# Will this change to a Trainium2 kernel pass its check?

The kernel runs 3 model parts in a row (opt350, modernb, gemma1b) on the 8 cores of one Trainium2 chip. It is written with Tile and Bass and kept as a source tree under src/, which a build step joins into one file. The check builds it, runs it in the instruction-level simulator with the race detector on, and compares the outputs with a reference. The source before the change passes.

## The change

~~~diff
--- a/src/common/lanes.py
+++ b/src/common/lanes.py
@@ -7,7 +7,7 @@
     time: float
 FLIGHT = 7
 FLIGHT_MAIN = 9
-FLIGHTS = {"o_mix0": 5.0, "o_gather0": 7.0, "o_mix1": 7.0, "o_ffn0": 7.0, "o_gather1": 8.0, "m_keys0": 9.0, "o_ffn1": 7.0, "m_ffnf": 6.0, "g_qkv": 6.0, "m_share": 6.0, "g_swap": 7.0}
+FLIGHTS = {"o_mix0": 5.0, "o_gather0": 7.0, "o_mix1": 7.0, "o_ffn0": 7.0, "o_gather1": 8.0, "m_keys0": 9.0, "o_ffn1": 7.0, "m_ffnf": 6.0, "g_qkv": 6.0, "m_share": 6.0, "g_swap": 6.0}
 SOON = -0.5
 WARM_MOST = 6
 LEAD = 1.5
@@ -48,7 +48,7 @@
                 if key in kw:
                     self.meter.arena.was_read(kw[key].tensor.name)
             if self.name != "gpsimd" and self.meter.section is None:
-                self.meter.last_made = made
+                self.meter.last_of[self.meter.arena.lane] = made
                 if self.name == "tensor":
                     self.meter.last_pe = made
             return made
@@ -58,7 +58,7 @@
         self.real, self.arena = nc, arena
         self.busy = dict.fromkeys(("tensor", "vector", "scalar", "gpsimd"), 0.0)
         self.engines = {name: Engine(self, name, getattr(nc, name)) for name in self.busy}
-        self.ready, self.last, self.last_pe, self.last_made, self.section = 0.0, None, None, None, None
+        self.ready, self.last, self.last_pe, self.last_of, self.section = 0.0, None, None, {}, None
     def __getattr__(self, name):
         return self.engines[name] if name in self.engines else getattr(self.real, name)
     def spend(self, engine, us):
--- a/src/common/stream.py
+++ b/src/common/stream.py
@@ -36,7 +36,7 @@
         arena = self.ctx.arena
         for name in self.behind.get(exchange, "").split():
             here, arena.now = arena.now, arena.phase_of[arena.bufs[name].born]
-            self.load(name, self.queue.pop(name)(), after=self.ctx.nc.last_made)
+            self.load(name, self.queue.pop(name)(), after=self.ctx.nc.last_of[arena.lane])
             arena.now = here
     def need(self, *names):
         assert not any(name in self.queue for name in names), f"{names} are needed before schedule.LOADS starts them"
--- a/src/gemma1b/attention.py
+++ b/src/gemma1b/attention.py
@@ -75,15 +75,5 @@
         if i % 6 == 5:
             yield FREE
     yield
-    m = A("g_m")
-    nc.vector.tensor_scalar(out=m[:], in0=out[:], scalar1=rec[:64], scalar2=None, op0=ALU.mult)
-    yield
-    ps = A.bank([128, 2, 64], BF16)
-    for c in range(2):
-        nc.tensor.transpose(ps[:, c], m[:, c * 128 : (c + 1) * 128], ctx.consts.ident[:64, :64])
-    yield
-    mixT = A.work("g_mixT", [128, HEADS, 2, SEQ], BF16, bufs=1)
-    nc.vector.tensor_copy(out=mixT[:], in_=ps[:].rearrange("p c (b j) -> p j c b", b=SEQ)[:, :HEADS])
-    ctx.g["mixT"] = mixT
-    yield
+    nc.vector.tensor_scalar(out=A("g_m")[:], in0=out[:], scalar1=rec[:64], scalar2=None, op0=ALU.mult)
 
--- a/src/gemma1b/ffn.py
+++ b/src/gemma1b/ffn.py
@@ -1,22 +1,29 @@
-from src.common.base import ALU, BF16
+from src.common.base import ACT, ALU, BF16
 from src.common.gelu import gelu_times, load_table
 from src.common.lanes import SENT
-from src.gemma1b.config import FC, FT, KC
+from src.gemma1b.config import FC, FT, HEADS, KC, SEQ, TOK
 from src.gemma1b.tiled import matmul_tiled, row_rstd, transposed, zero_bank
 def exchange_mix(ctx):
-    mixT, mixR = ctx.g["mixT"], ctx.arena("g_mixR")
-    stat = ctx.arena("g_mixS")
-    ctx.nc.real.gpsimd.memset(stat[:], 0.0)
+    m, mixR = ctx.arena("g_m"), ctx.arena("g_mixR")
+    for b in range(SEQ):
+        ctx.exchange.send("g_mix", mixR[32 * b : 32 * b + 32], m[32 * b : 32 * b + HEADS], gather="R j c -> S (R j) c")
+    ctx.exchange.arrive("g_mix")
+    ctx.nc.real.gpsimd.memset(ctx.arena("g_mixS")[:], 0.0)
     ctx.g["y"] = zero_bank(ctx)
-    ctx.exchange.send("g_mix", mixR[:].rearrange("p r k b -> p r (k b)"), mixT[:].rearrange("p j c b -> p (j c b)"), gather="R p f -> S p R f")
-    ctx.exchange.arrive("g_mix")
     yield SENT
 def project(ctx):
     yield ctx.stream.need("g_wo")
     nc, A = ctx.nc, ctx.arena
     mixR = A("g_mixR")
+    ps = A.bank([128, 2, 64], BF16)
+    for c in range(2):
+        nc.tensor.transpose(ps[:, c], mixR[:, c * 128 : (c + 1) * 128], ctx.consts.ident[:64, :64])
+    yield
     stat = A("g_mixS")
-    nc.vector.tensor_copy(out=stat[:, :, :16].rearrange("p k (r b) -> p k r b", b=2), in_=mixR[:].rearrange("p r k b -> p k r b"))
+    out = stat[:, :, :TOK].rearrange("p (j c) (r b) -> p c j r b", c=2, b=SEQ)
+    source = ps[:].rearrange("p c (b r j) -> p c j r b", b=SEQ, j=HEADS)
+    nc.vector.tensor_copy(out=out[:, 0], in_=source[:, 0])
+    nc.scalar.activation(out=out[:, 1], in_=source[:, 1], func=ACT.Copy)
     yield
     y, wo = ctx.g["y"], A("g_wo")
     matmul_tiled(ctx, y, lambda j, at, width: [(stat[:, k], wo[:, k, at : at + width]) for k in range(8)])
--- a/src/gemma1b/plan.py
+++ b/src/gemma1b/plan.py
@@ -14,7 +14,7 @@
     Buf("g_wgate", (128, KC, FH), BF16, "g_load_o", "g_up", over="g_k"),
     Buf("g_wo", (128, 8, D), BF16, "g_load_w", "g_proj"),
     Buf("g_wdown", (FC, 8, D), BF16, "g_load_d", "g_down", over="m_wq m_wk"),
-    Buf("g_wup", (128, KC, FH), BF16, "g_load_o", "g_up"),
+    Buf("g_wup", (128, KC, FH), BF16, "g_load_u", "g_up"),
     Buf("g_vectors", (6, 128), BF16, "o_load", "g_tables"),
     Buf("g_gain_rows", (4, D), BF16, "o_load", "g_tables"),
     Buf("g_p", (128, 1152), BF16, "g_scores", "g_mix"),
@@ -28,8 +28,8 @@
     Buf("g_vwide", (TOK, SEQ, 8, HD // 8), BF16, "g_in", "g_rope"),
     Buf("g_vn", (1, SEQ, HD), BF16, "g_in", "g_mix"),
     Buf("g_pT", (128, 9, 128), BF16, "g_mix", "g_mix"),
-    Buf("g_m", (64, HD), BF16, "g_mix", "g_mix"),
-    Buf("g_mixR", (128, 8, 8, 2), BF16, "switch", "g_proj"),
+    Buf("g_m", (64, HD), BF16, "g_mix", "g_swap"),
+    Buf("g_mixR", (64, HD), BF16, "switch", "g_proj"),
     Buf("g_mixS", (128, 8, 32), BF16, "g_swap", "g_proj"),
     Buf("g_gelu", (128, FT), F32, "g_up", "g_up"),
     Buf("g_hid", (128, FT), BF16, "g_up", "g_up"),
--- a/src/schedule.py
+++ b/src/schedule.py
@@ -31,7 +31,7 @@
     ("m_load_a", "o_proj0 o_gather0 o_ffn0", "o_xT1 gains0 windows o_qkv1 ropes o_attn1", ""),
     ("m_load_f g_load_k", "o_sum0 m_norm0 m_qkv0 m_keys0", "o_attn1b o_mix1 gains1 o_proj1 o_gather1", "g_tables"),
     ("g_load_w", "m_attnf m_projf m_ffnf m_sumf g_in", "o_ffn1 o_sum1", ""),
-    ("", "g_qkv g_rope", "room o_y00 switch", "g_keys"),
+    ("g_load_u", "g_qkv g_rope", "room o_y00 switch", "g_keys"),
     ("g_load_o", "g_scores g_mix", "m_norm1 m_qkv1 room2", ""),
     ("g_load_d", "g_swap g_proj", "m_keys1 o_y01", ""),
     ("", "g_up g_down g_out", "m_attn1 m_proj1 m_share m_ffn m_sum", "m_proj0"),
@@ -44,7 +44,7 @@
     "g_swap": "switch", "g_up": "m_qkv1", "m_attn1": "m_keys0", "m_proj0": "attended0",
     "m_share": "m_proj0",
 }
-FASTER = {"g_up": "m_attn1", "m_sum": "g_out", "o_sum0": "o_proj1"}
+FASTER = {"g_up": "m_attn1", "o_sum0": "o_proj1"}
 REQUIRES = {name: f"{NEEDS.get(name, '')} {FASTER.get(name, '')}" for name in {**NEEDS, **FASTER}}
 TURNS = {"o_ffn0": ("o_attn1b", "o_mix1")}
 LOADS = {
~~~

## Review

The diff moves the transpose from attention.py into project in src/gemma1b/ffn.py and sends g_m itself in exchange_mix. The first question is what the rest of ffn.py does around that hunk: which lines follow the copy into g_mixS, and how y from zero_bank is used before and after the new A.bank allocation.

~~~text
$ cat -n src/gemma1b/ffn.py | sed -n '1,70p'
1	from src.common.base import ALU, BF16
2	from src.common.gelu import gelu_times, load_table
3	from src.common.lanes import SENT
4	from src.gemma1b.config import FC, FT, KC
5	from src.gemma1b.tiled import matmul_tiled, row_rstd, transposed, zero_bank
6	def exchange_mix(ctx):
7	    mixT, mixR = ctx.g["mixT"], ctx.arena("g_mixR")
8	    stat = ctx.arena("g_mixS")
9	    ctx.nc.real.gpsimd.memset(stat[:], 0.0)
10	    ctx.g["y"] = zero_bank(ctx)
11	    ctx.exchange.send("g_mix", mixR[:].rearrange("p r k b -> p r (k b)"), mixT[:].rearrange("p j c b -> p (j c b)"), gather="R p f -> S p R f")
12	    ctx.exchange.arrive("g_mix")
13	    yield SENT
14	def project(ctx):
15	    yield ctx.stream.need("g_wo")
16	    nc, A = ctx.nc, ctx.arena
17	    mixR = A("g_mixR")
18	    stat = A("g_mixS")
19	    nc.vector.tensor_copy(out=stat[:, :, :16].rearrange("p k (r b) -> p k r b", b=2), in_=mixR[:].rearrange("p r k b -> p k r b"))
20	    yield
21	    y, wo = ctx.g["y"], A("g_wo")
22	    matmul_tiled(ctx, y, lambda j, at, width: [(stat[:, k], wo[:, k, at : at + width]) for k in range(8)])
23	    yield
24	    rstd = []
25	    yield from row_rstd(ctx, y[:], rstd)
26	    x4 = A("g_x4")
27	    nc.vector.scalar_tensor_tensor(out=y[:], in0=y[:], scalar=rstd[0], in1=ctx.g["g_a2"][:], op0=ALU.mult, op1=ALU.mult)
28	    nc.vector.tensor_tensor(out=x4[:], in0=y[:], in1=A("g_x")[:], op=ALU.add)
29	    yield
30	def up(ctx):
31	    yield ctx.stream.need("g_wgate", "g_wup")
32	    nc, A, x4, w = ctx.nc, ctx.arena, ctx.arena("g_x4"), [ctx.arena("g_wgate"), ctx.arena("g_wup")]
33	    rstd = []
34	    yield from row_rstd(ctx, x4[:], rstd)
35	    h, hT = A("g_h"), A("g_hT")
36	    nc.vector.scalar_tensor_tensor(out=h[:], in0=x4[:], scalar=rstd[0], in1=ctx.g["g_m"][:], op0=ALU.mult, op1=ALU.mult)
37	    yield
38	    yield from transposed(ctx, h, "g_hT")
39	    load_table(ctx)
40	    ps = A.bank([128, 2, FT])
41	    for n in range(2):
42	        for k in range(KC):
43	            for j in range(4):
44	                nc.tensor.matmul(out=ps[32 * j : 32 * j + 32, n], lhsT=hT[:, k], rhs=w[n][:, k, j * FT : (j + 1) * FT], start=k == 0, stop=k == KC - 1, tile_position=(0, 32 * j))
45	    g = A("g_gelu")
46	    hid = A("g_hid")
47	    gelu_times(ctx, hid[:], ps[:, 0], ps[:, 1], g[:])
48	    yield
49	    ctx.g["z"] = zero_bank(ctx)
50	    hidT = A("g_hidT")
51	    pst = A.bank([FC, 2, 128], BF16)
52	    for c in range(2):
53	        nc.tensor.transpose(pst[:, c], hid[:, c * FC : (c + 1) * FC], ctx.consts.ident[:])
54	    yield
55	    nc.vector.tensor_copy(out=hidT[:], in_=pst[:])
56	    yield
57	def down(ctx):
58	    yield ctx.stream.need("g_wdown")
59	    nc, A, w, hidT = ctx.nc, ctx.arena, ctx.arena("g_wdown"), ctx.arena("g_hidT")
60	    ps = ctx.g["z"]
61	    matmul_tiled(ctx, ps, lambda j, at, width: [(hidT[:, i % 2, 32 * (i // 2) : 32 * (i // 2) + 32], w[:, i, at : at + width]) for i in range(8)])
62	    yield
63	    nc.vector.tensor_copy(out=A("g_part")[:], in_=ps[:])
64	    yield
~~~

Lines 10 and 22 show y allocated in exchange_mix and first handed to matmul_tiled in project; the change allocates A.bank between them, inside project. Line 5 names src/gemma1b/tiled.py as the source of zero_bank and matmul_tiled. What does zero_bank write, on which engine, and which PSUM partitions and tile positions does matmul_tiled use on y with stat as the left operand?

~~~text
$ cat -n src/gemma1b/tiled.py | sed -n '1,60p'
1	from src.common.base import ACT, BF16, F32
2	from src.common.norms import rsqrt
3	from src.gemma1b.config import D, EPS, SPLIT, WIDE
4	def row_rstd(ctx, src, out):
5	    nc, A = ctx.nc, ctx.arena
6	    junk = A("g_junk")
7	    part = A.work("g_ss", [128, 1], F32)
8	    nc.scalar.activation(out=junk[:], in_=src, func=ACT.Square, accum_out=part[:])
9	    yield
10	    ps = A.bank([128, 1])
11	    nc.tensor.matmul(out=ps[:], lhsT=ctx.consts.same[32][:], rhs=part[:], start=True, stop=True)
12	    yield
13	    out.append(rsqrt(nc, A, ps[:], 128, EPS, scale=1.0 / D))
14	    yield
15	def transposed(ctx, h, name):
16	    nc, A = ctx.nc, ctx.arena
17	    hT = A(name)
18	    ps = A.bank([128, 3, 128], BF16)
19	    for c in range(3):
20	        nc.tensor.transpose(ps[:, c], h[:, c * 128 : (c + 1) * 128], ctx.consts.ident[:])
21	    yield
22	    nc.vector.tensor_copy(out=hT[:, 0:3], in_=ps[:, :, 0:32])
23	    rest = ps[:, 0:2, 32:128].rearrange("p c (j t) -> p j c t", t=32)
24	    nc.scalar.activation(out=hT[:, 3:9].rearrange("p (j c) t -> p j c t", c=2), in_=rest, func=ACT.Copy)
25	    yield
26	def zero_bank(ctx, shape=(128, WIDE)):
27	    ps = ctx.arena.bank(list(shape))
28	    ctx.nc.vector.memset(ps[:], 0.0)
29	    return ps
30	def matmul_tiled(ctx, ps, pairs_of):
31	    todo = [pairs_of(j, at, width) for j, (at, width) in enumerate(SPLIT)]
32	    n = len(todo[0])
33	    for i in range(n):
34	        for j, (_, width) in enumerate(SPLIT):
35	            lhsT, rhs = todo[j][i]
36	            out = ps[32 * j : 32 * j + lhsT_cols(lhsT), :width]
37	            ctx.nc.tensor.matmul(out=out, lhsT=lhsT, rhs=rhs, start=i == 0, stop=i == n - 1, tile_position=(0, 32 * j))
38	def lhsT_cols(ap):
39	    n = 1
40	    for size in ap.shape[1:]:
41	        n *= size
42	    return n
~~~

Line 27 takes y from arena.bank and line 28 clears it on vector; matmul_tiled writes y from line 37, so y stays live from exchange_mix past the new bank of project. The next lines to read are those behind ctx.arena.bank, A.work and arena.lane in the diff. Does src/common/arena.py rotate banks per lane, and how deep is the rotation?

~~~text
$ cat -n src/common/arena.py | sed -n '60,139p'
60	            order, best, top = new, placed, height
61	    assert top <= limit, f"the plan needs {top} bytes of a partition, {limit} are there; live in each phase: {used}"
62	    offsets = {b.name: o for b, o in best}
63	    for over, below in glued.items():
64	        for q, next_one in zip(below, below[1:]):
65	            offsets[next_one.name] = offsets[q.name] + q.bytes
66	        offsets |= {b.name: offsets[below[0].name] + b.at for b in every if b.over == over}
67	    return offsets, top
68	class Arena:
69	    def __init__(self, tc, bufs, phase_of):
70	        self.tc = tc
71	        self.bufs = {b.name: b for b in bufs}
72	        self.offsets, self.top = place(bufs, phase_of)
73	        self.phase_of, self.now, self.lane = phase_of, 0, "main"
74	        self.tiles, self.consts, self.turns, self.traced = {}, {}, {}, set()
75	        self.bank_turn, self.unread, self.held, self.bank_count = 0, set(), set(), {}
76	        self.before = {b.name: [q.name for q in bufs if self.shares(b, q) and phase_of[q.dies] <= phase_of[b.born] and q.dies != b.born] for b in bufs}
77	    def shares(self, b, q):
78	        at, to = self.offsets[b.name], self.offsets[q.name]
79	        return b is not q and at < to + q.bytes and to < at + b.bytes
80	    def can_make(self, name):
81	        return all(self.bufs[q].dies in self.traced for q in self.before[name])
82	    def can_start(self, stage):
83	        return all(self.can_make(b.name) for b in self.bufs.values() if b.born == stage and b.name not in self.tiles)
84	    def blockers(self, stage):
85	        return {b.name: [q for q in self.before[b.name] if self.bufs[q].dies not in self.traced] for b in self.bufs.values() if b.born == stage and not self.can_make(b.name)}
86	    def open(self, stack):
87	        tc = self.tc
88	        self.pool = stack.enter_context(tc.tile_pool(name="plan", bufs=1))
89	        self.small = stack.enter_context(tc.tile_pool(name="work", bufs=2))
90	        self.banks = stack.enter_context(tc.tile_pool(name="banks", bufs=1, space=bass.MemoryType.PSUM))
91	    def __call__(self, name):
92	        b = self.bufs[name]
93	        lo, hi = self.phase_of[b.born], self.phase_of[b.dies]
94	        assert lo <= self.now <= hi, f"{name} lives in phases {lo}..{hi} ({b.born}..{b.dies}), used in {self.now}"
95	        if name not in self.tiles:
96	            busy = [q for q in self.before[name] if self.bufs[q].dies not in self.traced]
97	            assert not busy, f"{name} lies on bytes of {busy}, which are still in use"
98	            self.tiles[name] = self.pool.tile(list(b.shape), b.dtype, name=name, offset=self.offsets[name])
99	        return self.tiles[name]
100	    def slot(self, name):
101	        n = self.turns[name] = self.turns.get(name, -1) + 1
102	        t = self(name)
103	        return t[:, n % t.shape[1]]
104	    def work(self, name, shape, dtype, bufs=2):
105	        name = f"{name}_{self.lane}"
106	        return self.small.tile(list(shape), dtype, name=name, tag=name, bufs=bufs)
107	    def const(self, value):
108	        if value not in self.consts:
109	            t = self.consts[value] = self.small.tile([128, 1], F32, name=f"const{len(self.consts)}", bufs=1)
110	            self.tc.nc.gpsimd.memset(t[:], value)
111	        return self.consts[value]
112	    def bank(self, shape, dtype=F32, tag="any"):
113	        tag = {
114	            ("fast", "any"): "fast", ("fast", "mix"): "fast", ("fast", "x2"): "turn",
115	            ("main", "any"): "main", ("main", "x2"): "mix", ("side", "any"): "main", ("side", "x2"): "main",
116	        }.get((self.lane, tag), tag)
117	        if tag not in ("main", "borrowed"):
118	            at = {"fast": 4 + self.turns.get("fast", 0), "turn": 6, "mix": 7}[tag]
119	            if tag == "fast":
120	                self.turns["fast"] = 5 - at
121	            return self.bank_at(at, shape, dtype)
122	        return self.bank_at(self.take(1), shape, dtype)
123	    def next_bank(self, count=1):
124	        turns = [(self.bank_turn + k) % MAIN_BANKS for k in range(MAIN_BANKS)]
125	        free = lambda at: at % count == 0 and not {at, at + count - 1} & (self.unread | self.held)
126	        return next(filter(free, turns), None)
127	    def take(self, count):
128	        at = self.next_bank(count)
129	        assert at is not None, f"no bank is free: {self.unread} are not read yet, {self.held} are held"
130	        self.bank_turn = (at + count) % MAIN_BANKS
131	        self.unread |= {at, at + count - 1}
132	        self.bank_count[at] = count
133	        return at
134	    def idle_bank(self):
135	        at = self.next_bank()
136	        return None if at is None else self.bank_at(at, [128, BANK_F32], F32)
137	    def bank_pair(self):
138	        return self.bank_at(self.take(2), [128, 2 * BANK_F32], F32)
139	    def was_read(self, name):
~~~

Lines 113 to 133 show that main takes banks through take, which skips banks marked unread or held; where was_read clears is not yet shown. Hazards so far: two sends against one arrive on g_mix, g_m overwritten while sent, a load's after pointing wrong, banks. Where are send, arrive and last_of defined and used?

~~~text
$ grep -rnE 'def send|def arrive|exchange\.(send|arrive)|last_of|last_made|was_read|\.section|arena\.lane|\.lane =|FASTER|REQUIRES|FLIGHTS|g_swap|g_wup|g_load_u' src
src/opt350/proj.py:8:    ctx.exchange.send(f"o_mix{b.i}", out, in_, scatter="R p (S t) -> S p R t", sizes=dict(S=8))
src/opt350/proj.py:9:    ctx.exchange.arrive(f"o_mix{b.i}")
src/opt350/proj.py:38:        ctx.exchange.send(f"o_x1{i}{at}", A(name)[:], x1T[:, piece], gather="R p k t -> S p R k t")
src/opt350/proj.py:39:        ctx.exchange.arrive(f"o_x1{i}{at}")
src/opt350/finish.py:24:def send_y0(ctx, b):
src/opt350/ffn.py:35:        ctx.exchange.send(f"o_part{b.i}", partR[:, g], part[:], scatter="R (S r) c -> S (R r) c", sizes=dict(S=8))
src/opt350/ffn.py:36:    ctx.exchange.arrive(f"o_part{b.i}")
src/gemma1b/plan.py:17:    Buf("g_wup", (128, KC, FH), BF16, "g_load_o", "g_up"),
src/gemma1b/plan.py:33:    Buf("g_mixS", (128, 8, 32), BF16, "g_swap", "g_proj"),
src/gemma1b/ffn.py:11:    ctx.exchange.send("g_mix", mixR[:].rearrange("p r k b -> p r (k b)"), mixT[:].rearrange("p j c b -> p (j c b)"), gather="R p f -> S p R f")
src/gemma1b/ffn.py:12:    ctx.exchange.arrive("g_mix")
src/gemma1b/ffn.py:31:    yield ctx.stream.need("g_wgate", "g_wup")
src/gemma1b/ffn.py:32:    nc, A, x4, w = ctx.nc, ctx.arena, ctx.arena("g_x4"), [ctx.arena("g_wgate"), ctx.arena("g_wup")]
src/gemma1b/load.py:23:        ("g_v", lambda: keys(ctx, "v")), whole("g_wgate", "w_gate"), whole("g_wo", "w_o"), whole("g_wdown", "w_down", FC), whole("g_wup", "w_up"),
src/gemma1b/qkv.py:34:    ctx.exchange.send("g_qkv", A("g_rows")[:], cols[:], scatter="R (S b) c -> S (R b) c", sizes=dict(S=8))
src/gemma1b/qkv.py:35:    ctx.exchange.arrive("g_qkv")
src/modernb/finish.py:5:def send_y1(ctx, s):
src/modernb/ffn.py:55:    ctx.exchange.send("m_partf", A("m_partRf")[:], A("m_partf")[:], gather="R p c -> S p R c")
src/modernb/ffn.py:56:    ctx.exchange.arrive("m_partf")
src/modernb/ffn.py:69:        ctx.exchange.send("m_share", A(f"m_h2R{s.name}")[:], A(f"m_h2T{s.name}")[:], gather="R p k t -> S p R k t")
src/modernb/ffn.py:70:    ctx.exchange.arrive("m_share")
src/modernb/ffn.py:91:    ctx.exchange.send("m_part", A("m_partR")[:], part[:], scatter="R (S r) g c -> S (R r) g c", sizes=dict(S=8))
src/modernb/ffn.py:92:    ctx.exchange.arrive("m_part")
src/modernb/keys.py:2:def send_fast_rows(ctx):
src/modernb/keys.py:10:    ctx.exchange.send("m_keys0", A("m_yall")[:], out[:], gather="R v c -> S (R v) c")
src/modernb/keys.py:12:def send_values(ctx, s):
src/modernb/keys.py:13:    A, send, v = ctx.arena, ctx.exchange.send, ctx.arena(f"m_v{s.name}")
src/modernb/keys.py:22:    ctx.exchange.send(name, ctx.arena(f"m_all{s.name}")[:], flat, gather="R p f -> S p R f")
src/modernb/keys.py:23:    ctx.exchange.arrive(name)
src/schedule.py:6:from src.common.lanes import FLIGHTS, FREE, Lanes, Meter, ordered
src/schedule.py:36:    ("g_load_d", "g_swap g_proj", "m_keys1 o_y01", ""),
src/schedule.py:44:    "g_swap": "switch", "g_up": "m_qkv1", "m_attn1": "m_keys0", "m_proj0": "attended0",
src/schedule.py:47:FASTER = {"g_up": "m_attn1", "m_sum": "g_out", "o_sum0": "o_proj1"}
src/schedule.py:48:REQUIRES = {name: f"{NEEDS.get(name, '')} {FASTER.get(name, '')}" for name in {**NEEDS, **FASTER}}
src/schedule.py:52:    "m_keys0": "g_k", "m_partf": "g_v g_wo", "m_keys1": "g_wgate g_wdown g_wup",
src/schedule.py:89:        "g_swap": lambda: [g_ffn.exchange_mix(ctx)],
src/schedule.py:163:        ctx.lanes.run({"fast": [], "main": start, "side": []}, REQUIRES)
src/schedule.py:165:        ctx.lanes.ready["fast"] = START + FLIGHTS["o_mix0"]
src/schedule.py:166:        ctx.lanes.run({"fast": order(1), "main": main, "side": order(3)}, REQUIRES, TURNS)
src/common/arena.py:73:        self.phase_of, self.now, self.lane = phase_of, 0, "main"
(53 lines in all)
~~~

The grep places exchange_mix in stage g_swap at schedule.py line 89 and shows FASTER, REQUIRES and LOADS at lines 47 to 52; the definition of send is not among the printed lines, and last_of is new in the diff. The changed g_load_u and FASTER rows lie in this table. Which phases do the columns build, and which load follows which exchange?

~~~text
$ cat -n src/schedule.py | sed -n '18,97p'
18	from src.modernb import keys as m_keys
19	from src.modernb import load as m_load
20	from src.modernb import plan as m_plan
21	from src.modernb import qkv as m_qkv
22	from src.modernb import tables as m_tables
23	from src.modernb.config import FAST, SET0, SET1
24	from src.opt350 import attention, ffn, finish, load, proj, qkv
25	from src.opt350 import plan as opt_plan
26	from src.opt350.config import BLOCKS
27	B0, B1 = BLOCKS
28	PHASES = [
29	    ("o_load", "", "", ""),
30	    ("", "", "o_qkv0 o_attn0", ""),
31	    ("m_load_a", "o_proj0 o_gather0 o_ffn0", "o_xT1 gains0 windows o_qkv1 ropes o_attn1", ""),
32	    ("m_load_f g_load_k", "o_sum0 m_norm0 m_qkv0 m_keys0", "o_attn1b o_mix1 gains1 o_proj1 o_gather1", "g_tables"),
33	    ("g_load_w", "m_attnf m_projf m_ffnf m_sumf g_in", "o_ffn1 o_sum1", ""),
34	    ("", "g_qkv g_rope", "room o_y00 switch", "g_keys"),
35	    ("g_load_o", "g_scores g_mix", "m_norm1 m_qkv1 room2", ""),
36	    ("g_load_d", "g_swap g_proj", "m_keys1 o_y01", ""),
37	    ("", "g_up g_down g_out", "m_attn1 m_proj1 m_share m_ffn m_sum", "m_proj0"),
38	    ("", "", "m_out", ""),
39	]
40	PHASE_OF = {name: i for i, row in enumerate(PHASES) for names in row for name in names.split()}
41	NEEDS = {
42	    "o_gather0": "gains0", "m_norm0": "windows ropes", "o_y00": "m_ffnf", "g_scores": "g_keys", "switch": "m_ffnf o_ffn1",
43	    "g_qkv": "g_tables switch", "g_keys": "m_keys0", "m_keys1": "switch g_keys",
44	    "g_swap": "switch", "g_up": "m_qkv1", "m_attn1": "m_keys0", "m_proj0": "attended0",
45	    "m_share": "m_proj0",
46	}
47	FASTER = {"g_up": "m_attn1", "m_sum": "g_out", "o_sum0": "o_proj1"}
48	REQUIRES = {name: f"{NEEDS.get(name, '')} {FASTER.get(name, '')}" for name in {**NEEDS, **FASTER}}
49	TURNS = {"o_ffn0": ("o_attn1b", "o_mix1")}
50	LOADS = {
51	    "o_x100": "m_wq m_wk", "o_mix1": "m_wv", "o_part0": "m_wo", "o_x111": "m_wgate m_wup m_wdown g_wqkv",
52	    "m_keys0": "g_k", "m_partf": "g_v g_wo", "m_keys1": "g_wgate g_wdown g_wup",
53	}
54	def stages(ctx):
55	    attend1, attend1b, attend1c = attention.in_parts(ctx, B1)
56	    return {
57	        "o_qkv0": lambda: [ctx.consts.products(), qkv.transpose_x(ctx, B0), ctx.consts.more_products(), qkv.qkv(ctx, B0, ctx.columns.turn)],
58	        "o_attn0": lambda: [attention.attend(ctx, B0.tiles), proj.exchange_mix(ctx, B0)],
59	        "gains0": lambda: [load.early_gains(ctx, B0)],
60	        "gains1": lambda: [load.early_gains(ctx, B1)],
61	        "o_xT1": lambda: [qkv.transpose_x(ctx, B1)],
62	        "windows": lambda: [m_tables.windows(ctx)],
63	        "ropes": lambda: [m_tables.ropes(ctx)],
64	        "g_tables": lambda: [g_load.constants(ctx)],
65	        "o_qkv1": lambda: [qkv.qkv(ctx, B1)],
66	        "o_proj0": lambda: [proj.project(ctx, B0)],
67	        "o_gather0": lambda: [proj.gather_x1(ctx, B0)],
68	        "o_ffn0": lambda: [ffn.up(ctx, B0), ffn.down(ctx, B0)],
69	        "o_attn1": lambda: [attend1()],
70	        "o_attn1b": lambda: [attend1b()],
71	        "o_sum0": lambda: [finish.gains(ctx, B0), finish.finish(ctx, B0)],
72	        "o_mix1": lambda: [attend1c(), proj.exchange_mix(ctx, B1)],
73	        "m_norm0": lambda: [m_keys.send_fast_rows(ctx), m_qkv.norm(ctx, SET0)],
74	        "m_qkv0": lambda: [m_qkv.qkv(ctx, SET0)],
75	        "m_keys0": lambda: [m_keys.exchange(ctx, SET0)],
76	        "o_proj1": lambda: [proj.project(ctx, B1)],
77	        "o_gather1": lambda: [proj.gather_x1(ctx, B1)],
78	        "m_attnf": lambda: [m_attention.attend_fast(ctx)],
79	        "m_projf": lambda: [m_ffn.project(ctx, FAST)],
80	        "m_ffnf": lambda: [m_ffn.fast_ffn(ctx)],
81	        "m_sumf": lambda: [m_ffn.fast_sum(ctx)],
82	        "g_in": lambda: [g_qkv.take_input(ctx)],
83	        "g_keys": lambda: [g_load.transpose_keys(ctx)],
84	        "g_qkv": lambda: [g_qkv.qkv(ctx)],
85	        "g_rope": lambda: [g_qkv.rope(ctx)],
86	        "o_ffn1": lambda: [ffn.up(ctx, B1), ffn.down(ctx, B1)],
87	        "g_scores": lambda: [g_attention.scores(ctx), g_attention.softmax(ctx)],
88	        "g_mix": lambda: [g_attention.mix(ctx)],
89	        "g_swap": lambda: [g_ffn.exchange_mix(ctx)],
90	        "o_sum1": lambda: [finish.gains(ctx, B1), finish.finish(ctx, B1)],
91	        "m_norm1": lambda: [m_qkv.norm(ctx, SET1)],
92	        "room": lambda: [room()],
93	        "room2": lambda: [room()],
94	        "o_y00": lambda: [finish.send_y0(ctx, B0), finish.store_y0(ctx, B0)],
95	        "o_y01": lambda: [finish.send_y0(ctx, B1), finish.store_y0(ctx, B1)],
96	        "m_qkv1": lambda: [m_qkv.qkv(ctx, SET1)],
97	        "m_keys1": lambda: [m_keys.exchange(ctx, SET1)],
~~~

The source hunk in src/common/stream.py replaces last_made with last_of keyed by arena.lane, and line 52 of schedule.py names loads started behind exchanges, but no printed line yet shows the mechanism. How does stream.py decide when a load starts, and what does the after argument do?

~~~text
$ cat -n src/common/stream.py | sed -n '1,60p'
1	from concourse import mybir
2	from src.common.base import P
3	from src.common.lanes import At, columns
4	RUN = 512
5	RING = 12
6	RATE = 0.26e6
7	ISSUE = 0.4
8	START = 2.0
9	def split(cols, most=RUN):
10	    return next(r for r in range(min(most, cols), 0, -1) if cols % r == 0)
11	def matrix(out, src, rows=P):
12	    cols = src.shape[1]
13	    r = split(cols)
14	    view = src.rearrange("(k p) c -> p k c", p=rows)
15	    return [(out[:, :, at : at + r], view[:, :, at : at + r]) for at in range(0, cols, r)]
16	class Stream:
17	    def __init__(self, ctx, behind):
18	        self.ctx, self.n, self.done, self.arrival, self.queue, self.behind = ctx, 0, START, {}, {}, behind
19	        self.ring = [ctx.tc.alloc_semaphore(f"stream{i}") for i in range(RING)]
20	    def load(self, name, transfers, engine=None, after=None):
21	        ctx, sem = self.ctx, self.ring[self.n % RING]
22	        self.n += 1
23	        engine = engine or ctx.nc.sync
24	        size = sum(columns(out) for out, _ in transfers) * transfers[0][0].shape[0] * 2
25	        self.done = self.arrival[name] = max(self.done, ctx.nc.busy["tensor"] + 2.0) + max(size / RATE, ISSUE * len(transfers))
26	        with ctx.tc.tile_critical(name=f"load_{name}", done={(sem, 16 * len(transfers)): [ctx.arena(name)[:]]}):
27	            if after is not None:
28	                section = ctx.tc.active_crit_inst
29	                info = mybir.DependencyInfo(mybir.DependencyClass.Sync, mybir.DependencyReason.DATA)
30	                ctx.tc.add_manual_dep(section, after.ins.name, info, reason="pace of the weight stream")
31	            for out, in_ in transfers:
32	                engine.dma_start(out=out, in_=in_).then_inc(sem, 16)
33	    def later(self, name, make):
34	        self.queue[name] = make
35	    def sent(self, exchange):
36	        arena = self.ctx.arena
37	        for name in self.behind.get(exchange, "").split():
38	            here, arena.now = arena.now, arena.phase_of[arena.bufs[name].born]
39	            self.load(name, self.queue.pop(name)(), after=self.ctx.nc.last_made)
40	            arena.now = here
41	    def need(self, *names):
42	        assert not any(name in self.queue for name in names), f"{names} are needed before schedule.LOADS starts them"
43	        return At(max(self.arrival[name] for name in names))
~~~

stream.py line 39 makes a load wait on an instruction named by last_made; schedule.py lines 28 to 40 put g_swap and g_proj in the column that line 166 likely hands to lane fast, where bank alternates slots 4 and 5 without take. So y, the new bank and row_rstd's bank may be three in two slots. What does bank_at do to a slot whose tile is live?

~~~text
$ cat -n src/common/arena.py | sed -n '139,175p'
139	    def was_read(self, name):
140	        if name.startswith("bank"):
141	            at = int(name[4:].split("_")[0])
142	            self.unread -= {at, at + self.bank_count.get(at, 1) - 1}
143	    def hold(self, tile):
144	        self.held.add(int(tile[:].tensor.name[4:].split("_")[0]))
145	        return tile
146	    def free(self, tile):
147	        self.held.remove(int(tile[:].tensor.name[4:].split("_")[0]))
148	    def bank_at(self, at, shape, dtype):
149	        return self.banks.tile(list(shape), dtype, name=f"bank{at}", offset=at * BANK_F32 * 4)
~~~

Line 149 only requests a tile of pool banks at the byte offset of the slot; hold and free act on held, which next_bank consults and the fast branch at lines 117 to 121 does not. So nothing there saves y. Does order(1) in schedule.py take the column of g_swap and g_proj, and what runs in lane fast between g_swap and g_proj?

~~~text
$ cat -n src/schedule.py | sed -n '115,172p'
115	    names = ["o_mix0", "o_x100", "o_part0", "m_keys0", "o_mix1", "o_x110", "o_x111", "o_part1", "m_partf", "y00"]
116	    return Exchange(ctx, names, outs + [ctx.y0[0][:, :]])
117	def last_exchanges(ctx):
118	    A, ctx.y1 = ctx.arena, m_finish.y1_buffer(ctx)
119	    ctx.nc.real.gpsimd.memset(A("g_parts")[:], 0.0)
120	    outs = [A(n)[:] for n in ("m_all1", "m_vall1", "g_rows", "g_mixR", "g_parts", "m_h2R0", "m_h2R1", "m_partR")] + [ctx.y0[1][:, :], ctx.y1[:, :]]
121	    return Exchange(ctx, ["g_qkv", "g_mix", "m_keys1", "g_parts", "m_share", "m_part", "y01", "y10", "y11"], outs)
122	START = 17.2
123	def room():
124	    yield FREE
125	def switch(ctx):
126	    ctx.collective.close()
127	    ctx.exchange = last_exchanges(ctx)
128	    ctx.exchange.open(ctx.collective)
129	    yield FREE
130	def first_loads(ctx):
131	    ctx.consts = Consts(ctx)
132	    load.load_x(ctx)
133	    ctx.nc.scalar.preload_act_table_set("natural_log_exp_and_others")
134	    load.load_rest_of_x(ctx)
135	    load.load_rows(ctx)
136	    load.load_wo(ctx)
137	    ctx.consts.core_number()
138	    for b in BLOCKS:
139	        load.load_own(ctx, b)
140	    m_tables.load_rope(ctx)
141	    load.load_ffn(ctx)
142	    g_load.load_vectors(ctx)
143	    m_tables.picks(ctx)
144	    m_tables.gaps(ctx)
145	    m_load.queue(ctx)
146	    g_load.queue(ctx)
147	def run(tc, ins, outs, stack):
148	    arena = Arena(tc, opt_plan.BUFS + m_plan.BUFS + g_plan.BUFS, PHASE_OF)
149	    arena.open(stack)
150	    ctx = SimpleNamespace(tc=tc, nc=Meter(tc.nc, arena), ins=ins, outs=outs, arena=arena, m={})
151	    ctx.stream, ctx.lanes = Stream(ctx, LOADS), Lanes(ctx)
152	    ctx.pipeline = [Steps(ctx), Pipeline(ctx, "main")]
153	    make = stages(ctx)
154	    order = lambda lane: [(name, whole(make[name])) for row in PHASES for name in row[lane].split()]
155	    with ordered(tc), ExitStack() as ctx.collective:
156	        first_loads(ctx)
157	        arena.traced |= {"o_load"}
158	        arena.now = PHASE_OF["o_qkv0"]
159	        ctx.exchange = opt_exchanges(ctx)
160	        ctx.exchange.open(ctx.collective)
161	        main = order(2)
162	        start, main = main[:2], main[2:]
163	        ctx.lanes.run({"fast": [], "main": start, "side": []}, REQUIRES)
164	        ctx.lanes.at_least(START)
165	        ctx.lanes.ready["fast"] = START + FLIGHTS["o_mix0"]
166	        ctx.lanes.run({"fast": order(1), "main": main, "side": order(3)}, REQUIRES, TURNS)
167	        assert not ctx.stream.queue, list(ctx.stream.queue)
168	def whole(make):
169	    for gen in make():
170	        yield from gen
~~~

Lines 154 and 166 confirm lane fast for g_swap and g_proj, taken one after the other, so the bank order is y at one slot, ps at the other, row_rstd at the slot of y, while ffn.py line 27 still reads y. How does the library treat a pool tile requested at an offset whose earlier tile is used later: release, wait or refusal?

~~~text
$ grep -rnE 'offset.*(overlap|release)|overlap|released|was_released|use.after|after release|deadlock' lib/concourse
(library or docs, not printed)
~~~

Among the library hits are tile_scheduler.py near lines 95 to 224 on scheduler deadlocks and a released flag in tile_rust.pyi at lines 75 and 101; these lines do not give the rule for an explicit offset. Do the documentation pages say what happens when a new tile takes a slot whose earlier tile is still used afterwards, and when a slot is released?

~~~text
$ grep -rnE 'slot.*(wait|releas|reus)|releas.*(tile|slot)|offset=|live tile|older tile|tile.*deadlock|deadlock.*tile' docs
(library or docs, not printed)
~~~

The grep pointed to docs/trainium-docs/programming-models/02-tile.md lines 48 to 65 on hand placed tiles: they may overlap, and a first write to a new tile waits for earlier written tiles on those bytes. Still open is a later read of the earlier tile. Do lines 44 to 70 say whether it is refused, ends in a cycle of waits, or reads the newer bytes?

~~~text
$ cat -n docs/trainium-docs/programming-models/02-tile.md | sed -n '44,70p'
(library or docs, not printed)
~~~

Line 48 of that page says, of tiles placed by offset, that a first write waits for the last use of any tile written before it on those bytes; that fits y against row_rstd's tile. Still open from the diff are two sends under one arrive and the lane key. What do src/common lines show of send counts, waits and lane assignment?

~~~text
$ grep -rnE 'def (send|arrive|open)|then_inc|wait_ge|wait_for|expect|arena\.lane|\.sent\(|last_made|sems?\[|counts?\[|\.append\(\(' src/common
src/common/arena.py:32:        placed.append((b, offset))
src/common/arena.py:86:    def open(self, stack):
src/common/arena.py:132:        self.bank_count[at] = count
src/common/stream.py:32:                engine.dma_start(out=out, in_=in_).then_inc(sem, 16)
src/common/stream.py:39:            self.load(name, self.queue.pop(name)(), after=self.ctx.nc.last_made)
src/common/lanes.py:36:    SKIP = ("dma_start", "preload_act_table_set", "partition_id", "wait_ge")
src/common/lanes.py:51:                self.meter.last_made = made
src/common/lanes.py:61:        self.ready, self.last, self.last_pe, self.last_made, self.section = 0.0, None, None, None, None
src/common/lanes.py:83:        arena.now, arena.lane = arena.phase_of[name], lane
src/common/vectors.py:9:            parts.append((ctx.arena(rows)[n : n + k], src.rearrange("(k p) -> k p", p=P)))
src/common/exchange.py:9:    def open(self, stack):
src/common/exchange.py:13:    def send(self, name, out, in_, *, gather=None, scatter=None, sizes=None):
src/common/exchange.py:14:        inc = self.cc.remote_dma_broadcast_einops(out, in_, remote_sem=self.sems[name], repeat=gather, rearrange=scatter, sizes=sizes)
src/common/exchange.py:18:        sem, tc = self.sems[name], self.tc
src/common/exchange.py:30:    def arrive(self, name):
src/common/exchange.py:32:        self.cc.wait_inc(self.sems[name], total, acquire=outs)
src/common/exchange.py:33:        self.stream.sent(name)
src/common/pipeline.py:23:                made.then_inc(full, 1)
src/common/pipeline.py:25:                    engine.wait_ge(full, 1)
src/common/pipeline.py:26:                    copy().then_inc(empty, 1)
~~~

The grep showed exchange.py line 14 returning an increment per send and line 32 waiting for a total, but not how total is formed; lanes.py line 83 sets arena.lane per stage, and last_of is filled per lane only by the diff. Those two and the SBUF placement stay open.

## Verdict

1. The change sends g_m itself and moves the transpose into project, so its PSUM bank is taken after y's instead of before.
2. Stages g_swap and g_proj run in lane fast (schedule.py 36, 154, 166). There arena.py 113-121 alternates slots 4 and 5 and never consults unread or held; bank_at (148-149) places the tile by offset.
3. Before: y took one slot (ffn.py 10), row_rstd's bank (tiled.py 10) the other, so y stayed intact until ffn.py 27-28.
4. Now: y takes X, the transpose bank takes the other slot, row_rstd's bank takes X again. Its matmul (tiled.py 11) is the first write of a new tile on y's bytes. Per the Tile page it waits for y's last use, the read at ffn.py 28. That follows line 27, which needs rstd, which tiled.py 13 computes from that matmul. The waits form a cycle, which Tile's scheduler likely reports. This risk weighs most and likely fires.
5. Two sends with one arrive: exchange.py 14 and 32 show an increment and a total, not how they combine; open, weighed low, since opt350/ffn.py 35-36 has a similar form.
6. last_of keyed by lane (lanes.py 83), an unfilled key: open, low.
7. SBUF placement after the changed lifetimes of g_m and g_wup and the changed shape of g_mixR, and the dropped m_sum order: open; a placement failure would come before the cycle, but is less likely.

Forecast: deadlock.

## The check

~~~text
tile_stack_opt350_modernb_gemma1b.py: 39 modules, 2019 lines
E   concourse.bass_interp.DeadlockException: Deadlock detected!
E   Tile bank4_2749 (needed by I-2750, InstMatmult from src/common/lanes.py:46) is waiting for a slot of tag 'offset=8192 bytes=2048 bufs=1 align_bytes=32' of pool 'banks' (bufs=1); all of that tag's slots are held by bank4_2593.
E   If the tiles on a line above must be live at the same time, raise bufs= for their tag or give some of them another tag.
E   If tiles on the same bytes must be live at the same time, give one of them other bytes, for example with offset= or a larger ring window.
Core 0 deadlocked waiting for tile slot bank4_2749 (space=PSUM, bytes=262144, tag=Some("offset=8192 bytes=2048 bufs=1 align_bytes=32_banks_101")) in I-2750
(cores stuck: [0]; every core's waits and its program are in check.log)
1 failed
~~~

## Finding the cause

The check confirmed a build deadlock: bank4_2749, needed by I-2750, waits for the slot held by bank4_2593. Still unshown is whether bank4_2593 is y and I-2750 is the matmul of row_rstd, as the trace of ffn.py and tiled.py suggested. Which source lines and waits does check.log attach to these two tiles and that instruction?

~~~text
$ grep -rnE 'bank4_2593|bank4_2749|I-2750' check.log
2:Core 0, ins I-2752, InstActivation from src/common/lanes.py:46 deadlocked waiting for instruction I-2750, InstMatmult from src/common/lanes.py:46 to complete in instruction I-2752
7:Core 0, ins I-2760, InstMatmult from src/common/lanes.py:46 deadlocked waiting for instruction I-2750, InstMatmult from src/common/lanes.py:46 to start in instruction I-2760
177:Core 0, ins I-2855, InstMatmult from src/common/lanes.py:46 deadlocked waiting for instruction I-2750, InstMatmult from src/common/lanes.py:46 to start in instruction I-2855
181:Core 0, ins I-2856, InstMatmult from src/common/lanes.py:46 deadlocked waiting for instruction I-2750, InstMatmult from src/common/lanes.py:46 to start in instruction I-2856
185:Core 0, ins I-2857, InstMatmult from src/common/lanes.py:46 deadlocked waiting for instruction I-2750, InstMatmult from src/common/lanes.py:46 to start in instruction I-2857
189:Core 0, ins I-2858, InstTensorCopy from src/common/lanes.py:46 deadlocked waiting for instruction I-2750, InstMatmult from src/common/lanes.py:46 to start in instruction I-2858
195:Core 0, ins I-2859, InstActivation from src/common/lanes.py:46 deadlocked waiting for instruction I-2750, InstMatmult from src/common/lanes.py:46 to start in instruction I-2859
1612:Core 0, ins I-3974, BassTilePoolBoundary (release boundary of pool banks) from src/main.py:9 deadlocked waiting for instruction I-2750, InstMatmult from src/common/lanes.py:46 to complete in instruction I-3974
1772:Core 0, ins I-3975, BassTilePoolBoundary (release boundary of pool work) from src/main.py:9 deadlocked waiting for instruction I-2750, InstMatmult from src/common/lanes.py:46 to complete in instruction I-3975
2938:Core 0, ins I-4387, BassTileRelease from test_sim_stack_opt350_modernb_gemma1b.py::865 deadlocked waiting for instruction I-2750, InstMatmult from src/common/lanes.py:46 to complete in instruction I-4387
3418:Core 0, ins I-4780, BassTileRelease from test_sim_stack_opt350_modernb_gemma1b.py::865 deadlocked waiting for instruction I-2750, InstMatmult from src/common/lanes.py:46 to complete in instruction I-4780
4446:Core 0 deadlocked waiting for tile slot bank4_2749 (space=PSUM, bytes=262144, tag=Some("offset=8192 bytes=2048 bufs=1 align_bytes=32_banks_101")) in instruction I-2750
7401:E   Tile bank4_2749 (needed by I-2750, InstMatmult from src/common/lanes.py:46) is waiting for a slot of tag 'offset=8192 bytes=2048 bufs=1 align_bytes=32' of pool 'banks' (bufs=1); all of that tag's slots are held by bank4_2593.
~~~

The matches did not show what bank4_2593 is. The program dump is in check.log, so the same dump may give its users. Which pending instructions read or write bank4_2593?

~~~text
$ grep -rnE 'sym_ap\(bank[45]_2[5-9]' check.log
(not printed)
~~~

The patch must not move the overlap to the bank that mix still reads through out when g_m is made, as the diff's attention.py hunk shows. How many banks does mix take, in which order, and does its last bank stay in use until the g_m instruction, so that the order ps, y, row_rstd fits two slots?

~~~text
$ cat -n src/gemma1b/attention.py | sed -n '44,82p'
44	    for i, (lo, s) in enumerate(banks):
45	        nc.scalar.activation(out=p[:, lo : lo + s.shape[1]], in_=s[:], func=ACT.Exp, bias=top[:], scale=1.0, accum_out=sums[:, i : i + 1])
46	    A.free(banks[2][1])
47	    yield
48	    total = A.work("g_total", [128, 1], F32)
49	    nc.vector.tensor_reduce(out=total[:], in_=sums[:], axis=AX, op=ALU.add)
50	    total = fold(ctx, "total", total, ALU.add)
51	    rec = A.work("g_rec", [128, 1], F32)
52	    nc.vector.reciprocal(out=rec[:], in_=total[:])
53	    ctx.g["rec"] = rec
54	    yield FREE
55	def mix(ctx):
56	    yield ctx.stream.need("g_v")
57	    nc, A, p, v = ctx.nc, ctx.arena, ctx.arena("g_p"), ctx.arena("g_v")
58	    rec, vn = ctx.g["rec"], ctx.g["v"]
59	    pT = A("g_pT")
60	    for first, n in ((0, 5), (5, 4)):
61	        ps = A.bank([128, n, 128], BF16)
62	        for i in range(n):
63	            nc.tensor.transpose(ps[:, i], p[:, (first + i) * 128 : (first + i + 1) * 128], ctx.consts.ident[:])
64	        yield FREE
65	        copy(ctx, pT[:, first : first + n], ps[:])
66	    yield
67	    out = A.bank([64, HD])
68	    nc.vector.memset(out[:], 0.0)
69	    for i in range(CH + 1):
70	        u, c = divmod(i, HALF)
71	        for b in range(SEQ):
72	            rows, cols = slice(32 * b, 32 * b + HEADS), slice(64 * u + 32 * b, 64 * u + 32 * b + HEADS)
73	            lhsT, rhs = (pT[:, c, cols], v[:, b, i]) if i < CH else (pT[:1, c, cols], vn[:, b])
74	            nc.tensor.matmul(out=out[rows], lhsT=lhsT, rhs=rhs, start=i == 0, stop=i == CH, tile_position=(0, 32 * b))
75	        if i % 6 == 5:
76	            yield FREE
77	    yield
78	    nc.vector.tensor_scalar(out=A("g_m")[:], in0=out[:], scalar1=rec[:64], scalar2=None, op0=ALU.mult)
~~~

The earlier grep left open how exchange.py turns the returned increment of each send into the total of arrive, which decides whether two sends to g_mix are counted. What do send and arrive do with inc and total, and which tiles does arrive pass in acquire?

~~~text
$ cat -n src/common/exchange.py | sed -n '1,40p'
1	from concourse import mybir
2	from concourse.libnrt import CoreAddress, get_dma_mask_from_physical, logical_to_physical_core_id
3	from src.common.base import CORES, GROUPS
4	CORES_OF_NODE = 128
5	class Exchange:
6	    def __init__(self, ctx, names, outs):
7	        self.tc, self.names, self.sent, self.stream = ctx.tc, names, {}, ctx.stream
8	        self.outs = outs
9	    def open(self, stack):
10	        outs = [out for out in self.outs]
11	        self.cc = stack.enter_context(self.tc.collective(replica_groups=GROUPS, shared_outs=outs, sems=len(self.names)))
12	        self.sems = dict(zip(self.names, self.cc.sems))
13	    def send(self, name, out, in_, *, gather=None, scatter=None, sizes=None):
14	        inc = self.cc.remote_dma_broadcast_einops(out, in_, remote_sem=self.sems[name], repeat=gather, rearrange=scatter, sizes=sizes)
15	        total, outs = self.sent.get(name, (0, []))
16	        self.sent[name] = (total + inc, outs + [out])
17	    def collect(self, name, parts):
18	        sem, tc = self.sems[name], self.tc
19	        for arm in tc.SwitchCoreId([mybir.EngineType.Pool], n=CORES_OF_NODE):
20	            rank = arm.logical % CORES
21	            root = logical_to_physical_core_id(arm.logical - rank, arm.node_id_4)
22	            to = CoreAddress.from_physical(root)
23	            mask = get_dma_mask_from_physical(arm.pa.phys, root)
24	            for slot, in_ in parts:
25	                self.cc.remote_dma(slot(rank), in_, remote_sem=sem, pid=to.pnc, routing_id=to.rid, dma_engine_mask=mask)
26	            if rank == 0:
27	                senders = (logical_to_physical_core_id(arm.logical + r, arm.node_id_4) for r in range(CORES))
28	                total = sum(get_dma_mask_from_physical(sender, root).bit_count() for sender in senders)
29	                self.cc.wait_inc(sem, total * len(parts), acquire=[slot(r) for slot, _ in parts for r in range(CORES)])
30	    def arrive(self, name):
31	        total, outs = self.sent.pop(name)
32	        self.cc.wait_inc(self.sems[name], total, acquire=outs)
33	        self.stream.sent(name)
~~~

The users of bank4_2593 were not shown. attention.py takes two transposition banks and then out, which stays read until line 78. exchange.py lines 15, 16 and 32 add both sends into one total, closing that hazard. Does taking the transposition bank before y remove the cycle?

The build stops at I-2750, the matmul that needs bank4_2749. Its slot is held by bank4_2593, likely y. Lane fast alternates slots 4 and 5 (arena.py lines 118 to 121). The change takes y in exchange_mix, then a new A.bank in project, then row_rstd takes a third, which returns to y's slot. The scheduler holds I-2750 until y's last use, but y is still read by the scalar_tensor_tensor and tensor_tensor after row_rstd, and these need rstd, which the matmul feeds. The line that set it off is ps = A.bank([128, 2, 64], BF16) in project, taken after y; before the change that bank was taken in attention.py, before y.

~~~diff
--- a/src/gemma1b/ffn.py
+++ b/src/gemma1b/ffn.py
@@ -9,13 +9,14 @@
         ctx.exchange.send("g_mix", mixR[32 * b : 32 * b + 32], m[32 * b : 32 * b + HEADS], gather="R j c -> S (R j) c")
     ctx.exchange.arrive("g_mix")
     ctx.nc.real.gpsimd.memset(ctx.arena("g_mixS")[:], 0.0)
+    ctx.g["mix_bank"] = ctx.arena.bank([128, 2, 64], BF16)
     ctx.g["y"] = zero_bank(ctx)
     yield SENT
 def project(ctx):
     yield ctx.stream.need("g_wo")
     nc, A = ctx.nc, ctx.arena
     mixR = A("g_mixR")
-    ps = A.bank([128, 2, 64], BF16)
+    ps = ctx.g["mix_bank"]
     for c in range(2):
         nc.tensor.transpose(ps[:, c], mixR[:, c * 128 : (c + 1) * 128], ctx.consts.ident[:64, :64])
     yield
~~~

The build likely passes the slot cycle: the transposition bank takes one slot, y the slot of out, and row_rstd the slot of the transposition bank, whose last reads are the two copies into g_mixS. The check likely passes, as the send counts add up and the column order of g_mixS is unchanged.

~~~text
tile_stack_opt350_modernb_gemma1b.py: 39 modules, 2020 lines
Relative error of output 0 in the simulator: 4.241e-03
Relative error of output 1 in the simulator: 6.567e-03
Relative error of output 2 in the simulator: 9.398e-03
1 passed
~~~

The fix was run again with one part left out at a time (lines of the changed kernel):
- src/gemma1b/ffn.py:12: needed; without it: E   KeyError: 'mix_bank'
- src/gemma1b/ffn.py:18: needed; without it: E   concourse.bass_interp.DeadlockException: Deadlock detected!

## Why

In lane fast, arena.py lines 117 to 121 give default-tag banks PSUM slots 4 and 5 in turn without consulting unread or held. The change takes y in exchange_mix, a transposition bank in project, then row_rstd's bank, which returns to y's slot. The build deadlocked with matmul I-2750 waiting for the slot held by bank4_2593. The printed messages name neither row_rstd nor y; the alternation points to them: y is still read by the operation that needs rstd, which row_rstd's matmul feeds. With the transposition bank taken before y, the check passed; with project taking its own bank after y again, it deadlocked.

In these runs, one bank taken between y and row_rstd's bank in the two-slot rotation deadlocked, while the transposition bank taken before y, with none between, held, as in the source before the change.

Read before the verdict: src/gemma1b/ffn.py:1-70, src/gemma1b/tiled.py:1-60, src/common/arena.py:60-139, src/schedule.py:18-97, src/common/stream.py:1-60, src/common/arena.py:139-175, src/schedule.py:115-172, docs/trainium-docs/programming-models/02-tile.md:44-70.
